# Will this change to a Trainium2 kernel pass its check?

The kernel runs 3 model parts in a row (fnetl, yuan, dsdec) on the 8 cores of one Trainium2 chip. It is written with Tile and Bass and kept as a source tree under src/, which a build step joins into one file. The check builds it, runs it in the instruction-level simulator with the race detector on, and compares the outputs with a reference. The source before the change passes.

## The change

~~~diff
--- a/src/dsdec/stage_ffn.py
+++ b/src/dsdec/stage_ffn.py
@@ -47,11 +47,12 @@
         dve.hold(nc.tensor, made)
         for part in range(2):
             out = a.bank(3 + part, KD // 2 * B).rearrange("p (m t) -> p m t", m=KD // 2)
-            for m in range(KD // 2):
-                for k in range(len(FT)):
-                    rows = FT[k][1]
-                    w = a["WDN"][:rows, k, cols(KD // 2 * part + m)]
-                    ins = nc.tensor.matmul(out[:, m, :], w, a["HID3"][:rows, k, :], start=k == 0, stop=k == len(FT) - 1)
+            last = len(FT) - 1
+            for m, k in [(m, k) for m in range(KD // 2) for k in range(last)] + [(m, last) for m in range(KD // 2)]:
+                w = a["WDN"][: FT[k][1], k, cols(KD // 2 * part + m)]
+                ins = nc.tensor.matmul(
+                    out[:, m, :], w, a["HID3"][: FT[k][1], k, :], start=k == 0, stop=k == last, skip_group_check=True
+                )
             line, engine = (act, nc.scalar) if part else (dve, nc.vector)
             copy = nc.scalar.copy if part else nc.vector.tensor_copy
             pe.hold(engine, pe.tick(ins))
--- a/src/yuan/attend.py
+++ b/src/yuan/attend.py
@@ -74,7 +74,7 @@
         return self.kit.pe.tick(ins)
 def run(kit, s):
     nc, a, pe, act, dve = kit.nc, kit.arena, kit.pe, kit.act, kit.dve
-    p, heads = Projection(kit), [Head(kit, 0), Head(kit, 1)]
+    p, heads = Projection(kit, s), [Head(kit, 0), Head(kit, 1)]
     p.raw(0)
     p.raw(1)
     p.turn(0)
--- a/src/yuan/project.py
+++ b/src/yuan/project.py
@@ -5,12 +5,13 @@
 ORDER = (("WK", 0), ("WQ", 0), ("WK", 1), ("WQ", 1))
 RAW, TURNED, VALUES = (0, 1), (2, 3), (2, 3, 4)
 class Projection:
-    def __init__(self, kit):
+    def __init__(self, kit, s):
         self.kit, a = kit, kit.arena
         self.z = a["GZ"][:].rearrange("p r (k t) -> p r k t", k=KZ)
         self.products, self.turns, self.turned, self.values_out = [], [], [], []
         by_block = a["GZC"][:].rearrange("p k (r t) -> p k r t", r=8)
         self.by_block = kit.dve.tick(kit.nc.vector.tensor_copy(by_block, self.z.rearrange("p r k t -> p k r t")))
+        s.ends(kit.dve, *a.get("GZ", "GZC"))
     def raw(self, j):
         kit, (name, head) = self.kit, ORDER[j]
         nc, a, pe, dve = kit.nc, kit.arena, kit.pe, kit.dve
--- a/src/yuan/stage_attention.py
+++ b/src/yuan/stage_attention.py
@@ -5,7 +5,7 @@
 def run(kit):
     nc, a, pe, act, dve = kit.nc, kit.arena, kit.pe, kit.act, kit.dve
     with kit.section("yuan_attention") as s:
-        kit.warm(s, 7, 5)
+        kit.warm(s, 7, 2)
         mixed = attend.run(kit, s)
         kit.stream.feed(until="WU", after=(pe, 2))
         act.hold(nc.tensor, mixed)
@@ -20,6 +20,6 @@
         s.last()
         s.ends(pe, *a.get("AB", "QK", "V", "P", "PTT", "MIX", "WO", "CB"))
         s.ends(act, *a.get("QK", "V", "P", "PTT", "MIX", "STAT"))
-        s.ends(dve, *a.get("GZ", "GZC", "AB", "COS2", "SIN2", "V", "P", "PTT", "STAT"))
+        s.ends(dve, *a.get("AB", "COS2", "SIN2", "V", "P", "PTT", "STAT"))
         s.ends_all(pe, act, dve)
 
~~~

## Review

Nothing has been read so far; the change touches the FFN down-projection loop, the release of GZ and GZC, and a warm-up count. What does the whole of src/yuan/project.py do with GZ and GZC?

~~~text
$ cat -n src/yuan/project.py | sed -n '1,80p'
1	from concourse import mybir
2	from src.common.constants import TURN_Y
3	from src.yuan.config import KZ, SCALE, T, TT
4	MULT = mybir.AluOpType.mult
5	ORDER = (("WK", 0), ("WQ", 0), ("WK", 1), ("WQ", 1))
6	RAW, TURNED, VALUES = (0, 1), (2, 3), (2, 3, 4)
7	class Projection:
8	    def __init__(self, kit):
9	        self.kit, a = kit, kit.arena
10	        self.z = a["GZ"][:].rearrange("p r (k t) -> p r k t", k=KZ)
11	        self.products, self.turns, self.turned, self.values_out = [], [], [], []
12	        by_block = a["GZC"][:].rearrange("p k (r t) -> p k r t", r=8)
13	        self.by_block = kit.dve.tick(kit.nc.vector.tensor_copy(by_block, self.z.rearrange("p r k t -> p k r t")))
14	    def raw(self, j):
15	        kit, (name, head) = self.kit, ORDER[j]
16	        nc, a, pe, dve = kit.nc, kit.arena, kit.pe, kit.dve
17	        if j >= 2:
18	            dve.hold(nc.tensor, self.products[j - 2])
19	        out = a.bank(RAW[j % 2], T)
20	        for k in range(KZ):
21	            w = a[name][:, k, 128 * head : 128 * head + 128]
22	            ins = nc.tensor.matmul(out, w, self.z[:, :, k, :], start=k == 0, stop=k == KZ - 1)
23	        pe.hold(nc.vector, pe.tick(ins))
24	        if j >= 2:
25	            pe.hold(nc.vector, self.turns[j - 2])
26	        ab = a["AB"][:, j % 2]
27	        nc.vector.tensor_tensor(ab[:, 0, :], out, a["COS2"][:], MULT)
28	        self.products.append(dve.tick(nc.vector.tensor_tensor(ab[:, 1, :], out, a["SIN2"][:], MULT)))
29	    def turn(self, j):
30	        kit = self.kit
31	        nc, a, pe, act, dve = kit.nc, kit.arena, kit.pe, kit.act, kit.dve
32	        if j >= 2:
33	            act.hold(nc.tensor, self.turned[j - 2])
34	        dve.hold(nc.tensor, self.products[j])
35	        out, ab = a.bank(TURNED[j % 2], T), a["AB"][:, j % 2]
36	        nc.tensor.matmul(out, a["CB"][:, :128], ab[:, 0, :], start=True, stop=False)
37	        ins = nc.tensor.matmul(out, a["CB"][:, TURN_Y : TURN_Y + 128], ab[:, 1, :], start=False, stop=True)
38	        self.turns.append(pe.tick(ins))
39	        pe.hold(nc.scalar, self.turns[j])
40	        scale = SCALE if ORDER[j][0] == "WQ" else 1.0
41	        self.turned.append(act.tick(nc.scalar.mul(a["QK"][:, j, :], out, scale)))
42	    def values(self, i):
43	        kit, (first, count) = self.kit, TT[i]
44	        out = kit.arena.bank(VALUES[i], 256, rows=count)
45	        for k in range(KZ):
46	            z = kit.arena["GZC"][:, k, first : first + count]
47	            ins = kit.nc.tensor.matmul(out, z, kit.arena["WV"][:, k, :], start=k == 0, stop=k == KZ - 1)
48	        return kit.pe.tick(ins)
49	    def values_leave(self, i, full, line, engine):
50	        kit, count = self.kit, TT[i][1]
51	        copy = kit.nc.scalar.copy if line is kit.act else kit.nc.vector.tensor_copy
52	        kit.pe.hold(engine, full)
53	        self.values_out.append((line, line.tick(copy(kit.arena["V"][:count, i, :], kit.arena.bank(VALUES[i], 256, rows=count)))))
54	def keys(kit, head):
55	    return kit.arena["QK"][:, ORDER.index(("WK", head)), :]
56	def queries(kit, head):
57	    return kit.arena["QK"][:, ORDER.index(("WQ", head)), :]
~~~

GZ is read by the tensor engine in raw (line 22) through self.z and GZC in values (lines 46 to 47), and the constructor issues the copy on the vector engine at line 13. The constructor in src/yuan/project.py is where the change places the early release of GZ and GZC. Where in src/ are ends, ends_all, last, warm, section and hold defined, and which lines name GZ or GZC?

~~~text
$ grep -rnE 'def (ends|ends_all|last|warm|section|hold|tick|get|bank|feed)\b|"GZC?"' src
src/schedule.py:45:    send(gather(flat(a["ZN"]), a["GZ"][:]), to_root(a["Y0R"][:80, :], a["Y0G"][:], lambda r: a["Y0G"][:, r, :]))
src/common/section.py:13:    def ends(self, line, *tensors):
src/common/section.py:15:    def ends_all(self, *lines):
src/common/section.py:20:    def last(self):
src/common/kit.py:18:    def section(self, name):
src/common/kit.py:20:    def warm(self, s, bank, microseconds):
src/common/arena.py:28:    def get(self, *names):
src/common/arena.py:30:    def bank(self, i, cols, *, rows=128, at=0, dtype=mybir.dt.float32):
src/common/lines.py:6:    def tick(self, instruction):
src/common/lines.py:10:    def hold(self, engine, count=None):
src/common/stream.py:21:    def feed(self, size=None, *, until=None, after=None):
src/common/stream.py:47:    def hold(self, engine, *keys):
src/common/plan.py:78:    "GZ": ("IN", 0, (128, 8, 320), bf),
src/common/plan.py:79:    "GZC": ("IN", 5120, (128, 8, 320), bf),
src/yuan/project.py:10:        self.z = a["GZ"][:].rearrange("p r (k t) -> p r k t", k=KZ)
src/yuan/project.py:12:        by_block = a["GZC"][:].rearrange("p k (r t) -> p k r t", r=8)
src/yuan/project.py:46:            z = kit.arena["GZC"][:, k, first : first + count]
src/yuan/stage_attention.py:23:        s.ends(dve, *a.get("GZ", "GZC", "AB", "COS2", "SIN2", "V", "P", "PTT", "STAT"))
src/yuan/attend.py:84:    s.ends(pe, *a.get("GZ", "WK", "WQ"))
src/yuan/attend.py:99:    s.ends(pe, *a.get("GZC", "WV"))
~~~

src/yuan/stage_attention.py does not release GZ or GZC for the tensor engine; the grep shows src/yuan/attend.py lines 84 and 99 doing so. What stands between those lines in run, and after which reads are the tensor-engine releases made?

~~~text
$ cat -n src/yuan/attend.py | sed -n '75,150p'
75	def run(kit, s):
76	    nc, a, pe, act, dve = kit.nc, kit.arena, kit.pe, kit.act, kit.dve
77	    p, heads = Projection(kit), [Head(kit, 0), Head(kit, 1)]
78	    p.raw(0)
79	    p.raw(1)
80	    p.turn(0)
81	    p.raw(2)
82	    p.turn(1)
83	    p.raw(3)
84	    s.ends(pe, *a.get("GZ", "WK", "WQ"))
85	    p.turn(2)
86	    act.hold(nc.tensor, p.turned[1])
87	    heads[0].score()
88	    heads[0].maxima()
89	    heads[0].exponentials()
90	    p.turn(3)
91	    act.hold(nc.tensor, p.turned[3])
92	    dve.hold(nc.tensor, p.products[3])
93	    heads[1].score()
94	    heads[1].maxima()
95	    dve.hold(nc.tensor, p.by_block)
96	    full = [p.values(0), p.values(1)]
97	    act.hold(nc.tensor, heads[0].raised[0])
98	    full.append(p.values(2))
99	    s.ends(pe, *a.get("GZC", "WV"))
100	    heads[0].normalise()
101	    heads[1].exponentials()
102	    p.values_leave(0, full[0], act, nc.scalar)
103	    p.values_leave(1, full[1], dve, nc.vector)
104	    p.values_leave(2, full[2], dve, nc.vector)
105	    act.hold(nc.tensor, heads[0].raised[1])
106	    kit.warm(s, 5, 1)
107	    full = heads[0].turn()
108	    turned = heads[0].turned_leave(full, act, nc.scalar)
109	    heads[1].normalise()
110	    act.hold(nc.tensor, heads[1].raised[1])
111	    kit.warm(s, 0, 0.6)
112	    act.hold(nc.tensor, turned)
113	    for line, count in p.values_out:
114	        line.hold(nc.tensor, count)
115	    mixed = heads[0].mix()
116	    full = heads[1].turn()
117	    turned = heads[1].turned_leave(full, dve, nc.vector)
118	    kit.warm(s, 0, 0.6)
119	    pe.hold(nc.scalar, mixed)
120	    act.tick(nc.scalar.copy(a["MIX"][:, 0, :], a.bank(MIXED[0], T)))
121	    dve.hold(nc.tensor, turned)
122	    pe.hold(nc.scalar, heads[1].mix())
123	    kit.warm(s, 0, 0.4)
124	    return act.tick(nc.scalar.copy(a["MIX"][:, 1, :], a.bank(MIXED[1], T)))
~~~

The grep placed ends, ends_all and last in src/common/section.py at lines 13, 15 and 20. How is a release recorded there, by position of the line's counter at the call or by tensor name?

~~~text
$ cat -n src/common/section.py | sed -n '1,60p'
1	class Section:
2	    def __init__(self, kit, name):
3	        self.kit, self.done = kit, {}
4	        self.guard = kit.tc.tile_critical(name=name, done=self.done)
5	    def __enter__(self):
6	        for line in self.kit.lines:
7	            line.n = 0
8	        self.kit.arena.touched.clear()
9	        self.kit.arena.used.clear()
10	        self.kit.stream.enter(self)
11	        self.guard.__enter__()
12	        return self
13	    def ends(self, line, *tensors):
14	        self.at(line.sem, line.n, tensors)
15	    def ends_all(self, *lines):
16	        for line in lines:
17	            self.ends(line, *(self.kit.arena.banks[i] for i in sorted(self.kit.arena.touched)))
18	    def at(self, sem, value, tensors):
19	        self.done.setdefault((sem, value), []).extend(t[:] for t in tensors)
20	    def last(self):
21	        for line in self.kit.lines:
22	            if line.n:
23	                line.chain()
24	                line.tick(line.engine.nop())
25	                self.at(line.sem, line.n, ())
26	    def __exit__(self, *exc):
27	        listed = {t.name for tensors in self.done.values() for t in tensors}
28	        missing = {name for name in self.kit.arena.used if self.kit.arena.placed[name].name not in listed}
29	        assert exc[0] or not missing, f"done= leaves out {sorted(missing)}: the section would drain"
30	        for line in self.kit.lines:
31	            assert exc[0] or not line.n or (line.sem, line.n) in self.done, "last() is missing"
32	        return self.guard.__exit__(*exc)
~~~

The diff shows the FFN loop nest reordered so that each accumulation group starts before others finish. What stands around that loop in src/dsdec/stage_ffn.py, and which banks and holds does it use?

~~~text
$ cat -n src/dsdec/stage_ffn.py | sed -n '1,80p'
1	from concourse import mybir
2	from src.common import norm
3	from src.common.layout import cols
4	from src.dsdec import small_norm
5	from src.dsdec.config import B, FT, KD
6	ACTF, MULT = mybir.ActivationFunctionType, mybir.AluOpType.mult
7	def run(kit):
8	    nc, a, pe, act, dve = kit.nc, kit.arena, kit.pe, kit.act, kit.dve
9	    with kit.section("dsdec_ffn") as s:
10	        ident, total = a["CB"][:, :128], a.bank(0, KD * B)
11	        nc.tensor.matmul(total, ident, a["X3T"][:], start=True, stop=False)
12	        kit.warm(s, 4, 3)
13	        for r in range(8):
14	            ins = nc.tensor.matmul(total, ident, a["GO"][:, r, :], start=False, stop=r == 7)
15	        x4 = total.rearrange("p (m t) -> p m t", m=KD)
16	        pe.hold(nc.vector, pe.tick(ins))
17	        scaled = small_norm.scaled(kit, s, x4, "dsdec_g_m")
18	        dve.hold(nc.scalar, scaled)
19	        dve.hold(nc.tensor, scaled)
20	        gates, ups = ([a.bank(bank, 3 * B).rearrange("p (m t) -> p m t", m=3) for bank in banks] for banks in ((1, 6), (2, 7)))
21	        tail, full = FT[5][1], []
22	        for m, (first, count) in enumerate(FT):
23	            at = 64 if count == tail else 0
24	            outs = (gates[m // 3][:count, m % 3, :], "WG3"), (ups[m // 3][at : at + count, m % 3, :], "WU3")
25	            for k in range(KD):
26	                for out, name in outs:
27	                    ins = nc.tensor.matmul(out, a[name][:, k, first : first + count], a["H3T"][:, k, :], start=k == 0, stop=k == KD - 1)
28	            if m == 0:
29	                known, rate = small_norm.rate(kit, x4, a.bank(5, B))
30	                nc.scalar.preload_act_table(ACTF.Silu)
31	                act.hold(nc.vector, known)
32	                dve.tick(nc.vector.tensor_copy(a["X4"][:], x4))
33	            if m % 3 == 2:
34	                full.append(pe.tick(ins))
35	        dve.chain()
36	        for half, rows, at, m in ((0, 128, 0, slice(0, 3)), (1, 128, 0, slice(0, 2)), (1, tail, 64, slice(2, 3))):
37	            pe.hold(nc.vector, full[half])
38	            blocks, count = slice(m.start + 3 * half, m.stop + 3 * half), m.stop - m.start
39	            gate, up, gated = a["GT3"][:rows, 0, blocks, :], a["GT3"][:rows, 1, blocks, :], a["SG3"][:rows, blocks, :]
40	            over = norm.over(rate[:rows], count)
41	            dve.hold(nc.scalar, dve.tick(nc.vector.tensor_tensor(gate, gates[half][:rows, m, :], over, MULT)))
42	            dve.tick(nc.vector.tensor_tensor(up, ups[half][at : at + rows, m, :], over, MULT))
43	            act.hold(nc.vector, act.tick(nc.scalar.activation(gated, gate, ACTF.Silu)))
44	            dve.chain()
45	            made = dve.tick(nc.vector.tensor_tensor(a["HID3"][:rows, blocks, :], gated, up, MULT))
46	        s.ends(pe, a["H3T"])
47	        dve.hold(nc.tensor, made)
48	        for part in range(2):
49	            out = a.bank(3 + part, KD // 2 * B).rearrange("p (m t) -> p m t", m=KD // 2)
50	            for m in range(KD // 2):
51	                for k in range(len(FT)):
52	                    rows = FT[k][1]
53	                    w = a["WDN"][:rows, k, cols(KD // 2 * part + m)]
54	                    ins = nc.tensor.matmul(out[:, m, :], w, a["HID3"][:rows, k, :], start=k == 0, stop=k == len(FT) - 1)
55	            line, engine = (act, nc.scalar) if part else (dve, nc.vector)
56	            copy = nc.scalar.copy if part else nc.vector.tensor_copy
57	            pe.hold(engine, pe.tick(ins))
58	            line.tick(copy(a[f"FS{part}"][:], out))
59	            s.ends(line, a[f"FS{part}"])
60	        s.last()
61	        s.ends(pe, *a.get("X3T", "GO", "CB", "SQ3", "ONES_B", "WG3", "WU3", "HID3", "WDN"))
62	        s.ends(act, *a.get("SQ3", "LNR", "EPS", "SG3", "GT3"))
63	        s.ends(dve, *a.get("X4", "H3T", "LNR", "VECB", "SG3", "GT3", "HID3"))
64	        s.ends_all(pe, act, dve)
~~~

Lines 84 and 99 of src/yuan/attend.py release GZ and GZC for the tensor engine after raw(3) and values(2); src/yuan/project.py line 13 is the vector copy, so the earlier vector release still follows it. Hazards open: the start flag in one bank at lines 48 to 54 of src/dsdec/stage_ffn.py, early reuse of region IN. What do docs say on start and skip_group_check?

~~~text
$ grep -rnE 'skip_group_check|pending.?zero|zero.?region|start=True|accumulation group' docs
(library or docs, not printed)
~~~

The first search concerns the start flag; another part of the change is the release. Which lines of src/ use skip_group_check elsewhere, and which name region IN and its tensors?

~~~text
$ grep -rnE 'skip_group_check|"IN"|IN0|IN1|f"IN' src
src/schedule.py:29:    halves = (gather(flat(kit.arena[f"{name}{part}"]), kit.arena[f"IN{part}"][:]) for part in range(2))
src/schedule.py:48:    with kit.exchange.over(*a.get("SUM0", "SUM1", "IN0", "IN1", "RATE")):
src/schedule.py:55:    rows = [scatter(a[f"OUT{part}"][:], a[f"IN{part}"][:]) for part in range(2)]
src/schedule.py:78:    send(*(to_root(flat(a[f"FS{part}"]), a[f"IN{part}"][:], lambda r, part=part: a[f"IN{part}"][:, r, 0:192]) for part in range(2)))
src/common/plan.py:12:    "IN": 10240,
src/common/plan.py:68:    "IN0": ("IN", 0, (128, 8, 320), bf),
src/common/plan.py:69:    "IN1": ("IN", 5120, (128, 8, 320), bf),
src/common/plan.py:78:    "GZ": ("IN", 0, (128, 8, 320), bf),
src/common/plan.py:79:    "GZC": ("IN", 5120, (128, 8, 320), bf),
src/fnetl/stage_ffn.py:31:        got = a[f"IN{part}"][:].rearrange("p r (k t) -> p r k t", k=4)
src/fnetl/stage_ffn.py:86:        s.ends(pe, *a.get("IN0", "IN1", "WU1"))
src/fnetl/dft.py:27:                start=i == 0 and m % 3 == 0, stop=i == KT - 1, skip_group_check=True,
src/fnetl/dft.py:50:            value(m), a["XO"][:80, cols(m)], ident[:80, :80], start=m % 4 == 0, stop=False, skip_group_check=True
src/fnetl/dft.py:62:                    value(m), a[place][:, k, cols(m)], pt[:, k, c, :], start=False, stop=last, skip_group_check=True
src/dsdec/stage_finish.py:11:                ins = nc.tensor.matmul(total, a["CB"][:, :128], a[f"IN{part}"][:, r, 0:192], start=r == 0, stop=r == 7)
src/dsdec/stage_finish.py:22:        s.ends(pe, *a.get("IN0", "IN1", "CB", "Y2T"))
src/yuan/stage_ffn.py:11:        parts = [a[f"IN{part}"][:].rearrange("p r (k t) -> p r k t", k=KD // 2) for part in range(2)]
src/yuan/stage_ffn.py:49:        s.ends(pe, *a.get("IN0", "IN1", "WG", "WU"))
src/yuan/stage_finish.py:9:        pe.hold(nc.vector, fold.receive(kit, s, part, part, first=True, place="IN"))
~~~

docs/trainium-docs/memories/02-psum.md lines 124 to 173 describe written bits that a start clears for a whole 2 KiB bank on the quadrants touched; src/fnetl/dft.py lines 27 and 50 start once per several m, unlike the changed loop. What exactly happens to a start=False write with cleared bits and the check skipped?

~~~text
$ cat -n docs/trainium-docs/memories/02-psum.md | sed -n '124,175p'
(library or docs, not printed)
~~~

The bit rule makes bank 3 or 4 sizes decisive. What are B, KD and FT in src/dsdec/config.py, with the row count of the last FT block?

~~~text
$ grep -rnE . src/dsdec/config.py
1:B, D, HEADS, LATENT, TURNED, PAST = 24, 2048, 16, 512, 64, 1024
2:MINE = B // 8
3:KD = D // 128
4:KC = LATENT // 128
5:TILES = PAST // 128
6:DOWN = 72
7:HID = 5472 // 8
8:FT = [(128 * m, min(128, HID - 128 * m)) for m in range(6)]
9:SCALE = 0.072168784
10:HEAD_ROW = LATENT + TURNED
11:ROW = 2 * HEAD_ROW + DOWN
12:ALL = ("core_a", "core_b", "hbm")
13:SPEC = {
14:    "dsdec_w_q": (None, ALL),
15:    "dsdec_w_kv": (None, ALL),
16:    "dsdec_lat_past": (ALL, None, None),
17:    "dsdec_rot_past": (ALL, None, None),
18:    "dsdec_w_uk": (None, ALL, None),
19:    "dsdec_w_uv": (None, ALL, None),
20:    "dsdec_w_o": (ALL, None),
21:    "dsdec_w_gate": (None, ALL),
22:    "dsdec_w_up": (None, ALL),
23:    "dsdec_w_down": (ALL, None),
24:}
~~~

src/dsdec/config.py gives KD 16, B 24, so each part holds 8 slices of 24, 192 columns of one bank, and the psum page says a start clears the bits of its whole bank on the quadrants that the matmul writes. The values FS0 and FS1 are sent on by src/schedule.py line 78 into IN0 and IN1 and reduced in src/dsdec/stage_finish.py line 11. Does the sum reach the kernel's output unattenuated?

~~~text
$ cat -n src/dsdec/stage_finish.py | sed -n '1,40p'
1	from concourse import mybir
2	from src.dsdec.config import B, KD
3	ADD, BF = mybir.AluOpType.add, mybir.dt.bfloat16
4	def run(kit):
5	    nc, a, pe, act, dve = kit.nc, kit.arena, kit.pe, kit.act, kit.dve
6	    with kit.section("dsdec_finish") as s:
7	        kit.warm(s, 4, 2)
8	        for part in range(2):
9	            total, m = a.bank(part, 192), slice(KD // 2 * part, KD // 2 * part + KD // 2)
10	            for r in range(8):
11	                ins = nc.tensor.matmul(total, a["CB"][:, :128], a[f"IN{part}"][:, r, 0:192], start=r == 0, stop=r == 7)
12	            pe.hold(nc.vector, pe.tick(ins))
13	            n = dve.tick(nc.vector.tensor_tensor(a["Y2T"][:, m, :], total.rearrange("p (m t) -> p m t", m=KD // 2), a["X4"][:, m, :], ADD))
14	            dve.hold(nc.tensor, n)
15	            rows, out = a.bank(2 + part, 1024, rows=B, dtype=BF), a[f"Y2R{part}"][:B, :]
16	            for j in range(8):
17	                ins = nc.tensor.transpose(rows[:, 128 * j : 128 * j + 128], a["Y2T"][:, 8 * part + j, :], a["CB"][:, :128])
18	            pe.hold(nc.scalar, pe.tick(ins))
19	            act.tick(nc.scalar.copy(out, rows))
20	            s.ends(act, a[f"Y2R{part}"])
21	        s.last()
22	        s.ends(pe, *a.get("IN0", "IN1", "CB", "Y2T"))
23	        s.ends(dve, *a.get("X4", "Y2T"))
24	        s.ends_all(pe, act, dve)
~~~

The finish stage adds the received FFN sum to X4 at full weight (src/dsdec/stage_finish.py line 13). The release remains: Section passes its done dictionary to tile_critical (src/common/section.py line 4). Where do the docs explain tile_critical's done entries?

~~~text
$ grep -rnE done= docs
(library or docs, not printed)
~~~

The search pointed to docs/trainium-docs/programming-models/02-tile.md lines 140 to 160 for done. When does a tile under several keys count as finished, and what makes an early key unsafe?

~~~text
$ cat -n docs/trainium-docs/programming-models/02-tile.md | sed -n '132,164p'
(library or docs, not printed)
~~~

By the done page, a tile listed with several keys counts as done once every one of them is reached. The comparison's limit was not read. Does the changed kernel give wrong values?

## Verdict

1. The change alters the down-projection order in src/dsdec/stage_ffn.py, moves the vector release of GZ and GZC, and shortens one warm-up.
2. Release: it follows the vector copy at src/yuan/project.py line 13. The tensor releases at src/yuan/attend.py lines 84 and 99 stay, after raw(3) and values(2). A tile listed with several keys counts as done once every one of them is reached, so later uses of IN0 and IN1 (same bytes, src/common/plan.py lines 68, 69, 78 and 79) still wait for both. Closed.
3. Down-projection: KD 16 and B 24 put 8 slices of 24 columns, 192 in all, in one bank per part. Before, each m finished its six blocks before the next start.
4. Now each m runs k 0 to 4, and the k 5 products follow for m 0 to 7. Each start clears the written bits of the whole bank on all quadrants. After the start of m 7, slices 0 to 6 have clear bits, so their k 5 product overwrites the sum of k 0 to 4. Slice 7 stays right.
5. skip_group_check=True silences the lint that would raise; the bits are known, clear on slices 0 to 6 and set on slice 7 when the k 5 products run, so no other error is expected.
6. FS0 and FS1 carry the loss, and src/dsdec/stage_finish.py line 13 adds it unscaled to the output. The comparison's limit was not read and stays open; a loss of five of six blocks likely exceeds it.

Forecast: wrong values.

## The check

~~~text
tile_stack_fnetl_yuan_dsdec.py: 41 modules, 1834 lines
Relative error of output 0 in the simulator: 2.731e-03
Relative error of output 1 in the simulator: 6.372e-03
Relative error of output 2 in the simulator: 3.557e-01
E   AssertionError: relative error 3.556535e-01 > 2e-2 in output 2
E   assert 0.35565349717095684 < 0.02
1 failed
~~~

## Finding the cause

The check answered wrong values: output 2 has relative error 3.557e-01 against a limit of 2e-2, while outputs 0 and 1 are within it. What are the present lines of the down-projection loop in src/dsdec/stage_ffn.py, and which start condition do they give?

~~~text
$ cat -n src/dsdec/stage_ffn.py | sed -n '46,66p'
46	        s.ends(pe, a["H3T"])
47	        dve.hold(nc.tensor, made)
48	        for part in range(2):
49	            out = a.bank(3 + part, KD // 2 * B).rearrange("p (m t) -> p m t", m=KD // 2)
50	            last = len(FT) - 1
51	            for m, k in [(m, k) for m in range(KD // 2) for k in range(last)] + [(m, last) for m in range(KD // 2)]:
52	                w = a["WDN"][: FT[k][1], k, cols(KD // 2 * part + m)]
53	                ins = nc.tensor.matmul(
54	                    out[:, m, :], w, a["HID3"][: FT[k][1], k, :], start=k == 0, stop=k == last, skip_group_check=True
55	                )
56	            line, engine = (act, nc.scalar) if part else (dve, nc.vector)
57	            copy = nc.scalar.copy if part else nc.vector.tensor_copy
58	            pe.hold(engine, pe.tick(ins))
59	            line.tick(copy(a[f"FS{part}"][:], out))
60	            s.ends(line, a[f"FS{part}"])
61	        s.last()
62	        s.ends(pe, *a.get("X3T", "GO", "CB", "SQ3", "ONES_B", "WG3", "WU3", "HID3", "WDN"))
63	        s.ends(act, *a.get("SQ3", "LNR", "EPS", "SG3", "GT3"))
64	        s.ends(dve, *a.get("X4", "H3T", "LNR", "VECB", "SG3", "GT3", "HID3"))
65	        s.ends_all(pe, act, dve)
~~~

src/dsdec/stage_ffn.py is read for its start condition; src/fnetl/dft.py line 27 has a start condition with m in it and skips the group check. How does that loop share one bank between several m with a single start?

~~~text
$ cat -n src/fnetl/dft.py | sed -n '12,66p'
12	    for i in range(KT):
13	        for c in range(2):
14	            at = 80 * (2 * i + c)
15	            ins = nc.tensor.transpose(turned[:, at : at + 80], a["CT"][:80, c, 128 * i : 128 * i + 128], ident[:80, :80])
16	    pe.hold(nc.vector, pe.tick(ins))
17	    ct_ready = dve.tick(nc.vector.tensor_copy(ctt[:].rearrange("p i t -> p (i t)"), turned))
18	    dve.hold(nc.tensor, ct_ready)
19	    full = {}
20	    for i in range(KT):
21	        if i % 2 == 0:
22	            hold(nc.tensor, f"X{i}")
23	        for m in range(KD):
24	            bank, at = BANK_OF[m]
25	            ins = nc.tensor.matmul(
26	                a.bank(bank, 160, at=at), a["X"][:, i, cols(m)], ctt[:, i, :],
27	                start=i == 0 and m % 3 == 0, stop=i == KT - 1, skip_group_check=True,
28	            )
29	            if i == KT - 1 and (m % 3 == 2 or m == KD - 1):
30	                full[bank] = pe.tick(ins)
31	    ready = {}
32	    for bank, count in full.items():
33	        line, engine = (act, nc.scalar) if bank % 2 else (dve, nc.vector)
34	        first, blocks = 3 * (bank - 1), min(3, KD - 3 * (bank - 1))
35	        both = a.bank(bank, 160 * blocks).rearrange("p (m c t) -> p m c t", m=blocks, c=2)
36	        pe.hold(engine, count)
37	        if line is act:
38	            nc.scalar.copy(pt[:, first : first + blocks, 0, :], both[:, :, 0, :])
39	            ins = nc.scalar.mul(pt[:, first : first + blocks, 1, :], both[:, :, 1, :], -1.0)
40	        else:
41	            nc.vector.tensor_copy(pt[:, first : first + blocks, 0, :], both[:, :, 0, :])
42	            ins = nc.vector.tensor_scalar_mul(pt[:, first : first + blocks, 1, :], both[:, :, 1, :], -1.0)
43	        ready[bank] = (line, line.tick(ins))
44	    meanwhile()
45	    def value(m):
46	        return a.bank(V_BANKS[m // 4], ROWS, at=ROWS * (m % 4))
47	    hold(nc.tensor, "XO")
48	    for m in range(KD):
49	        nc.tensor.matmul(
50	            value(m), a["XO"][:80, cols(m)], ident[:80, :80], start=m % 4 == 0, stop=False, skip_group_check=True
51	        )
52	    for k in range(KD):
53	        if k % 3 == 0:
54	            line, count = ready[BANK_OF[k][0]]
55	            line.hold(nc.tensor, count)
56	        for c, place in enumerate(("CD", "SD")):
57	            if k % 2 == 0:
58	                hold(nc.tensor, f"{place}{k}")
59	            last = k == KD - 1 and c == 1
60	            for m in range(KD):
61	                ins = nc.tensor.matmul(
62	                    value(m), a[place][:, k, cols(m)], pt[:, k, c, :], start=False, stop=last, skip_group_check=True
63	                )
64	                if last and m % 4 == 3:
65	                    pe.tick(ins)
66	    return pe.n - 1, pe.n
~~~

Line 54 starts at k 0 for every m; src/fnetl/dft.py lines 27 and 50 start at the first slice of a bank alone. This patch limits the start to the first product of each bank, leaving the order, the release and the warm-up as changed. Does output 2 then come within 2e-2?

The message names output 2 alone, with relative error 3.557e-01 above 2e-2. In src/dsdec/stage_ffn.py, line 51 runs k 0 to 4 for each of the 8 slices m of a bank and leaves k 5 of all slices to the end, while line 54 sets start at k 0 of every m. A start clears the written bits of the whole 2 KiB bank on the quadrants that the matmul writes. After the start of m 7, slices 0 to 6 have clear bits, so their k 5 products overwrite the partial sums instead of adding. This holds in banks 3 and 4 alike. FS0 and FS1 carry the loss to src/dsdec/stage_finish.py line 13. The new order in line 51 set it off; skip_group_check=True kept the lint silent.

~~~diff
--- a/src/dsdec/stage_ffn.py
+++ b/src/dsdec/stage_ffn.py
@@ -51,7 +51,7 @@
             for m, k in [(m, k) for m in range(KD // 2) for k in range(last)] + [(m, last) for m in range(KD // 2)]:
                 w = a["WDN"][: FT[k][1], k, cols(KD // 2 * part + m)]
                 ins = nc.tensor.matmul(
-                    out[:, m, :], w, a["HID3"][: FT[k][1], k, :], start=k == 0, stop=k == last, skip_group_check=True
+                    out[:, m, :], w, a["HID3"][: FT[k][1], k, :], start=m == k == 0, stop=k == last, skip_group_check=True
                 )
             line, engine = (act, nc.scalar) if part else (dve, nc.vector)
             copy = nc.scalar.copy if part else nc.vector.tensor_copy
~~~

The check likely passes. The one start per bank clears all bits; the first product of slices 1 to 7 then finds clear bits and overwrites stale data, and later products add. Output 2 should fall below 2e-2, and outputs 0 and 1 should keep 2.731e-03 and 6.372e-03.

~~~text
tile_stack_fnetl_yuan_dsdec.py: 41 modules, 1834 lines
Relative error of output 0 in the simulator: 2.731e-03
Relative error of output 1 in the simulator: 6.372e-03
Relative error of output 2 in the simulator: 7.368e-03
1 passed
~~~

## Why

In src/dsdec/stage_ffn.py the changed loop ran k 0 to 4 for each of the eight slices of a bank before any k 5 product, with a start at k 0 of every slice. docs/trainium-docs/memories/02-psum.md states that a matmul with start=True wipes the written bits of its whole 2 KiB bank on the quadrants it writes, and that one with start=False replaces elements whose bit is clear. So in banks 3 and 4 the k 5 products of slices 0 to 6 replaced their sums. With start=m == k == 0 as the sole edit, output 2 went from 3.557e-01 to 7.368e-03 and the check passed. In this down-projection, starting every slice failed with earlier slices unfinished; finishing each slice before the next start held, as did one start per bank with slices left open.

Read before the verdict: src/yuan/project.py:1-80, src/yuan/attend.py:75-150, src/common/section.py:1-60, src/dsdec/stage_ffn.py:1-80, docs/trainium-docs/memories/02-psum.md:124-175, src/dsdec/stage_finish.py:1-40, docs/trainium-docs/programming-models/02-tile.md:132-164.
